# Will this change to a Trainium2 kernel pass its check?

The kernel runs 4 model parts in a row (eva02, gmlpl, whispd, pythia410) on the 8 cores of one Trainium2 chip. It is written with Tile and Bass and kept as a source tree under src/, which a build step joins into one file. The check builds it, runs it in the instruction-level simulator with the race detector on, and compares the outputs with a reference. The source before the change passes.

## The change

~~~diff
--- a/src/eva02/ffn.py
+++ b/src/eva02/ffn.py
@@ -23,12 +23,15 @@
     s.keep(hid, a.pairs[pair], p.silu[i % 2])
     s.keep(st, w.hid, w.hst)
     return hid, st
+def normalize(env, s, w, mv_ready):
+    wait(env.nc.vector, mv_ready)
+    for i in range(w.n):
+        t = s.dve(env.nc.vector.tensor_scalar(out=w.hid[:, i, :], in0=w.hid[:, i, :], scalar1=w.mv[:, i, 0:1], scalar2=w.mv[:, i, 1:2], op0=Alu.subtract, op1=Alu.mult))
+    s.keep(t, w.mv)
+    return t
 def norm_hidden(env, s, p, k, w, mv_ready, banks, free=None):
     nc, a = env.nc, env.arena
-    wait(nc.vector, mv_ready)
-    for i in range(w.n):
-        t = s.dve(nc.vector.tensor_scalar(out=w.hid[:, i, :], in0=w.hid[:, i, :], scalar1=w.mv[:, i, 0:1], scalar2=w.mv[:, i, 1:2], op0=Alu.subtract, op1=Alu.mult))
-    s.keep(t, w.mv)
+    t = normalize(env, s, w, mv_ready)
     wait(nc.tensor, t, free)
     ready = []
     for j in range(c.FFK):
--- /dev/null
+++ b/src/eva02/pieces.py
@@ -0,0 +1,36 @@
+from concourse.mybir import ActivationFunctionType as Act
+from src.common.section import wait
+from src.common.warm import BANK
+from src.eva02 import config as c
+class Pieces:
+    def __init__(self, env, p, k, w):
+        self.env, self.nc, self.p, self.k, self.w = env, env.nc, p, k, w
+    def down(self, fill):
+        for j in range(c.FFK):
+            fill.add(lambda s, j=j: self.turn_hidden(s, j))
+        for i in range(self.w.n):
+            for h in range(2):
+                fill.add(lambda s, i=i, h=h: self.down_half(s, i, h))
+    def turn_hidden(self, s, j):
+        nc, p, w = self.nc, self.p, self.w
+        ps = self.env.arena.bank16(BANK, w.n * 128, c.FFW)
+        for i in range(w.n):
+            tr = nc.tensor.transpose(ps[:, i * 128:(i + 1) * 128], w.hid[:, i, j * c.FFW:(j + 1) * c.FFW], self.k.ident[:])
+        t = s.pe(tr)
+        wait(nc.scalar, t)
+        u = s.act(nc.scalar.activation(out=w.hidt[:, j, :], in_=ps, func=Act.Identity, scale=p.cols2("g_hid", j), bias=p.cols2("b_hid", j)))
+        s.keep(t, w.hid, self.k.ident)
+        s.keep(u, w.hidt, p.cols2.cols)
+        return u
+    def down_half(self, s, i, h):
+        nc, p, w, cols = self.nc, self.p, self.w, slice(h * 512, (h + 1) * 512)
+        ps = self.env.arena.bank(BANK)
+        for j in range(c.FFK):
+            mm = nc.tensor.matmul(ps, lhsT=w.hidt[:, j, i * 128:(i + 1) * 128], rhs=p.wdown[:, j, cols], start=j == 0, stop=j == c.FFK - 1)
+        t = s.pe(mm)
+        wait(nc.scalar, t)
+        u = s.act(nc.scalar.copy(w.part[:, i, cols], ps))
+        s.keep(t, w.hidt, p.wdown)
+        s.keep(u, w.part)
+        return u
+
--- a/src/eva02/steps.py
+++ b/src/eva02/steps.py
@@ -49,8 +49,9 @@
             free = cols.turn(env, k.ident, s)
             s.keep(free, cols.cols, env.arena.pairs[3])
 def pieces(env, n):
-    with Section(env, "pieces") as s:
-        env.fill.put(s, n)
+    if n:
+        with Section(env, "pieces") as s:
+            env.fill.put(s, n)
 def attend(env, pipe, rounds=None):
     with Section(env, "eva_attend") as s:
         pipe.use(s)
@@ -91,6 +92,12 @@
         used = {}
         for i in slots:
             used[i] = ffn.down_slot(env, s, p, w, i, i % 2, ready, used.get(i - 2))
+def norm_hidden(env, k, p, wave):
+    w = p.w[wave]
+    with Section(env, f"eva_norm_{wave}") as s:
+        done, mv = shared_stats.collect(env, s, k, w.st_all, w.mv, w.n, 6, c.EPS)
+        s.keep(done, env.arena.pairs[3])
+        s.keep(ffn.normalize(env, s, w, mv), w.hid)
 def finish(env, k, p, wave, pair, idle=0):
     with Section(env, f"eva_out_{wave}") as s:
         warm(env, s, k, idle)
--- /dev/null
+++ b/src/gmlpl/pieces.py
@@ -0,0 +1,39 @@
+from concourse.mybir import AluOpType as Alu
+from src.common.section import wait
+from src.common.warm import BANK
+from src.gmlpl import config as c
+class Pieces:
+    def __init__(self, env, p, k, w):
+        self.env, self.nc, self.p, self.k, self.w = env, env.nc, p, k, w
+    def output(self, fill):
+        for m in range(c.CK):
+            fill.add(lambda s, m=m: self.mix(s, m))
+        for i in range(self.w.n):
+            for h in range(2):
+                fill.add(lambda s, i=i, h=h: self.partial(s, i, h))
+    def mix(self, s, m):
+        nc, p, w = self.nc, self.p, self.w
+        t0, t1, last = w.tokens.start, w.tokens.stop, w.tiles[-1]
+        ps = self.env.arena.bank(BANK, t1 - t0)
+        nc.tensor.matmul(ps, lhsT=self.k.ones[:], rhs=p.bpos[:, t0:t1], start=True, stop=False)
+        for j in range(last + 1):
+            lo = max(t0, j * 128)
+            mm = nc.tensor.matmul(ps[:, lo - t0:], lhsT=p.v[j][:, m * 128:(m + 1) * 128], rhs=p.wt[:, j, lo:t1], start=False, stop=j == last)
+        t = s.pe(mm)
+        wait(nc.vector, t, s.bank7)
+        u = s.dve(nc.vector.tensor_tensor(out=w.u[:, m, :], in0=ps, in1=w.u[:, m, :], op=Alu.mult))
+        s.keep(t, *p.v[:last + 1], p.wt, p.bpos, self.k.ones)
+        s.keep(u, w.u)
+        return u
+    def partial(self, s, i, h):
+        nc, p, w, cols = self.nc, self.p, self.w, slice(h * 384, (h + 1) * 384)
+        ps = self.env.arena.bank(BANK, 384)
+        for m in range(c.CK):
+            mm = nc.tensor.matmul(ps, lhsT=w.u[:, m, i * 128:(i + 1) * 128], rhs=p.wout[:, m, cols], start=m == 0, stop=m == c.CK - 1)
+        t = s.pe(mm)
+        wait(nc.scalar, t)
+        u = s.act(nc.scalar.copy(w.part[:, i, cols], ps))
+        s.keep(t, w.u, p.wout)
+        s.keep(u, w.part)
+        return u
+
--- a/src/gmlpl/plan.py
+++ b/src/gmlpl/plan.py
@@ -7,6 +7,7 @@
     def __init__(self, env, k):
         a, s = env.arena, env.src
         t = a["front"].take
+        env.gmlp_weights = a["front"].at
         self.win = t("g_win", [128, c.KT, 2, c.CH])
         self.wout = t("g_wout", [128, c.CK, c.D])
         self.wpos = t("g_wpos", [128, c.TILES, c.TOKENS])
--- a/src/gmlpl/steps.py
+++ b/src/gmlpl/steps.py
@@ -32,6 +32,12 @@
 def project_main(env, k, p, wave):
     with Section(env, f"gmlp_main_{wave}") as s:
         s.keep(project.main_half(env, s, p, p.w[wave], (2, 3, 4)), *env.arena.pairs[1:3])
+def norm_gate(env, k, p, wave):
+    w = p.w[wave]
+    with Section(env, f"gmlp_norm_{wave}") as s:
+        done, mv = shared_stats.collect(env, s, k, w.st_all, w.mv, w.n, 6, c.EPS)
+        s.keep(done, env.arena.pairs[3])
+        spatial.norm_gate(env, s, p, w, mv)
 def mix(env, k, p, wave, idle=0):
     w, pairs = p.w[wave], env.arena.pairs
     with Section(env, f"gmlp_mix_{wave}") as s:
--- a/src/pythia410/attention.py
+++ b/src/pythia410/attention.py
@@ -38,7 +38,7 @@
     wait(nc.vector, e)
     wait(nc.vector, s.dve(nc.vector.reciprocal(p.sum[:], p.sum[:])))
     u = s.dve(nc.vector.tensor_scalar(out=p.p[:], in0=p.p[:], scalar1=p.sum[:], scalar2=None, op0=Alu.mult))
-    warm(env, s, k, 12)
+    env.fill.put(s, 2) or warm(env, s, k, 12)
     pt, pn = env.arena.bank16(banks[1], n), env.arena.bank16(banks[2], n, 1)
     wait(nc.tensor, u)
     t0 = s.pe(nc.tensor.transpose(pt, p.p[:, 0:c.PAST], k.ident[:n, :n]))
--- a/src/pythia410/cache.py
+++ b/src/pythia410/cache.py
@@ -1,11 +1,12 @@
 from concourse.mybir import AluOpType as Alu
 from src.common.section import wait
 from src.pythia410 import config as c
+CHUNKS = range(c.B // c.CHUNK)
 def turn_keys(env, s, p, k, chunks, banks, free=None):
     nc = env.nc
     done = []
     for n, i in enumerate(chunks):
-        kc = p.kc[i % c.RING]
+        kc = p.kc[i]
         ps = env.arena.bank16(banks[n % len(banks)], c.CHUNK * 128).rearrange("p (b s) -> p b s", b=c.CHUNK)
         wait(nc.tensor, free if n < len(banks) else done[n - len(banks)])
         for b in range(c.CHUNK):
--- a/src/pythia410/config.py
+++ b/src/pythia410/config.py
@@ -12,7 +12,6 @@
 ROT = 8
 EPS = 1e-5
 CHUNK = 8
-RING = 3
 SHARDS = {
     "pythia410_w_q": (None, ALL8), "pythia410_w_k": (None, ALL8), "pythia410_w_v": (None, ALL8),
     "pythia410_b_q": (ALL8,), "pythia410_b_k": (ALL8,), "pythia410_b_v": (ALL8,),
--- a/src/pythia410/load.py
+++ b/src/pythia410/load.py
@@ -3,19 +3,19 @@
     past = env.src(f"pythia410_{name}_past")
     return [(tile, tile[:, (0 if name == "k" else first):(n if name == "k" else first + n), h * c.HD:(h + 1) * c.HD], past[first:first + n, h].rearrange("b s e -> s b e")) for h in range(2)]
 def keys(env, p, stream, chunks, after=None):
-    stream.load(*[piece(env, "k", p.kc[i % c.RING], i * c.CHUNK, c.CHUNK) for i in chunks], after=after)
+    stream.load(*[piece(env, "k", p.kc[i], i * c.CHUNK, c.CHUNK) for i in chunks], after=after)
 def values(env, p, stream, after=None):
     stream.load(*[piece(env, "v", p.vc, i, c.B // 2) for i in (0, c.B // 2)], after=after)
-def weights(env, p, stream, after=None):
+def by_k(env, n):
+    return env.src("pythia410_w_" + n).rearrange("(k p) n -> p k n", p=128)
+def attention_weights(env, p, stream, after=None):
     s = env.src
-    by_k = lambda n: s("pythia410_w_" + n).rearrange("(k p) n -> p k n", p=128)
     small = p.cols.loads() + [(p.cs, p.cs[:, i, :], env.ins["pythia410_" + n][0].partition_broadcast(c.B)) for i, n in enumerate(("cos", "sin"))]
     small += [(p.bqkv, p.bqkv[:, i, :], s("pythia410_b_" + n).unsqueeze(0)) for i, n in enumerate(("q", "k", "v"))]
-    stream.load(
-        small,
-        [(p.wqkv, p.wqkv[:, :, i, :], by_k(n)) for i, n in enumerate(("q", "k", "v"))],
-        [(p.wup, p.wup[:], by_k("up"))],
-        [(p.wdown, p.wdown[:], by_k("down"))],
-        [(p.wo, p.wo[:], s("pythia410_w_o"))],
-        [(p.brow[i], p.brow[i][:], s("pythia410_b_" + n).unsqueeze(0)) for i, n in enumerate(("o", "down"))], after=after)
+    stream.load(small, [(p.wqkv, p.wqkv[:, :, i, :], by_k(env, n)) for i, n in enumerate(("q", "k", "v"))], [(p.wo, p.wo[:], s("pythia410_w_o"))], after=after)
+def ffn_weights(env, p, stream, after=None):
+    s = env.src
+    stream.load([(p.wup, p.wup[:], by_k(env, "up"))], [(p.wdown, p.wdown[:], by_k(env, "down"))], after=after)
+def rows(env, p, stream):
+    stream.load([(p.brow[i], p.brow[i][:], env.src("pythia410_b_" + n).unsqueeze(0)) for i, n in enumerate(("o", "down"))])
 
--- a/src/pythia410/plan.py
+++ b/src/pythia410/plan.py
@@ -5,31 +5,44 @@
 class Plan:
     def __init__(self, env, k):
         a, s = env.arena, env.src
-        t = a["wave_b"].take
-        self.kt = t("p_kt", [128, c.B, c.KEYS])
-        self.kc = [t(f"p_kc{i}", [128, c.CHUNK, c.COLS]) for i in range(c.RING)]
-        self.qd = a["wave_a"].take("p_qd", [128, c.B, 2 * c.B])
+        zone = a["wave_a"]
+        zone.rewind()
+        self.kt = zone.take("p_kt", [128, c.B, c.KEYS])
+        self.kc = [zone.take(f"p_kc{i}", [128, c.CHUNK, c.COLS]) for i in range(c.B // c.CHUNK)]
+        assert zone.at <= env.block_diagonal
+        zone.rewind(env.block_diagonal)
+        self.qd = zone.take("p_qd", [128, c.B, 2 * c.B])
         a["front"].rewind()
-        t = a["front"].take
-        self.vc = t("p_vc", [128, c.B, c.COLS])
+        self.vc = a["front"].take("p_vc", [128, c.B, c.COLS])
+        self.brow = [a["front"].take(f"p_brow{i}", [1, c.D]) for i in range(2)]
+        assert a["front"].at <= env.gmlp_weights
+        zone = a["side"]
+        zone.rewind()
+        t = zone.take
         self.wqkv = t("p_wqkv", [128, c.KT, 3, c.COLS])
         self.wo = t("p_wo", [128, c.D])
-        self.wup = t("p_wup", [128, c.KT, c.FF])
-        self.wdown = t("p_wdown", [128, c.FK, c.D])
         self.bqkv = t("p_bqkv", [1, 3, c.COLS])
         self.cs = t("p_cs", [c.B, 2, c.ROT])
         self.tab = t("p_tab", [c.B, 2, 4, c.ROT])
-        self.hid = t("p_hid", [128, c.FK, c.B])
         self.ha = t("p_ha", [128, c.KT, c.B])
         self.hm = t("p_hm", [128, c.KT, c.B])
-        self.ln = NormBuffers(a["front"], "p_ln", c.B, c.D, k.power)
         vec = [(n, s("pythia410_" + n), 128) for n in ("g_a", "b_a", "g_m", "b_m", "b_up")]
-        self.cols = Columns(env, a["front"], "p", 6, vec)
-        a["wave_a"].rewind()
-        t = a["wave_a"].take
-        self.brow = [t(f"p_brow{i}", [1, c.D]) for i in range(2)]
+        self.cols = Columns(env, zone, "p", 6, vec)
+        assert zone.at <= env.whisp_kept
+        zone.rewind(env.whisp_outputs)
+        self.wup = t("p_wup", [128, c.KT, c.FF])
+        self.wdown = t("p_wdown", [128, c.FK, c.D])
+        self.hid = t("p_hid", [128, c.FK, c.B])
+        zone = a["main"]
+        zone.rewind(env.main_free)
+        t = zone.take
+        self.part = t("p_part", [c.B, c.D])
+        self.land = t("p_land", [c.B, 1, c.D])
+        assert zone.at <= env.whisp_y[0]
+        zone.rewind(env.whisp_y[1])
         self.x = t("p_x", [c.B, c.D])
         self.xn = t("p_xn", [c.B, c.D])
+        self.ln = NormBuffers(zone, "p_ln", c.B, c.D, k.power)
         self.rt = t("p_rt", [c.B, 4, 4, c.ROT], F32)
         self.qkv = t("p_qkv", [c.B, 3, c.COLS])
         self.vt = t("p_vt", [128, c.B])
@@ -40,8 +53,6 @@
         self.pn = t("p_pn", [1, 2 * c.B])
         self.new = t("p_new", [128, c.B], F32)
         self.mixt = t("p_mixt", [128, c.B])
-        self.part = t("p_part", [c.B, c.D])
-        self.land = t("p_land", [c.B, 1, c.D])
         self.yown = t("p_yown", [c.OWN, c.D])
         self.y = t("p_y", [c.B, c.D])
 
--- a/src/pythia410/project.py
+++ b/src/pythia410/project.py
@@ -54,7 +54,7 @@
         mm = nc.tensor.matmul(ps, lhsT=p.ha[:, kt, :], rhs=p.wqkv[:, kt].rearrange("p a n -> p (a n)"), start=False, stop=kt == c.KT - 1)
     t = s.pe(mm)
     s.keep(t, p.ha, p.wqkv, p.bqkv, k.ones)
-    warm(env, s, k, 8)
+    env.fill.put(s, 2) or warm(env, s, k, 8)
     heads = ps[:, 0:256].rearrange("p (h e) -> p h e", h=4)
     out = p.qkv[:, 0:2, :].rearrange("p a (h e) -> p (a h) e", h=2)
     lo, hi = heads[:, :, 0:n], heads[:, :, n:2 * n]
--- a/src/pythia410/steps.py
+++ b/src/pythia410/steps.py
@@ -9,11 +9,10 @@
 def tokens(env, k, p, y, idle=0):
     with Section(env, "pythia_in") as s:
         warm(env, s, k, idle)
-        t = p.cols.turn(env, k.ident, s)
         u = project.enter(env, s, p, k, y, 0)
-        warm(env, s, k, 16)
+        env.fill.put(s, 3) or warm(env, s, k, 16)
         prime(env, s, k, Act.Gelu_apprx_tanh)
-        ha, hm = project.activations(env, s, p, k, (4, 6), u, t)
+        ha, hm = project.activations(env, s, p, k, (4, 6), u)
         got = project.qkv(env, s, p, k, 2, ha)
         u, v = attention.place(env, s, p, k, 4, got, ha)
         hid = output.up(env, s, p, 3, hm)
--- a/src/schedule.py
+++ b/src/schedule.py
@@ -9,10 +9,12 @@
 from src.eva02 import load as eload
 from src.eva02 import steps as eva
 from src.eva02.attention import Pipeline
+from src.eva02.pieces import Pieces as EvaPieces
 from src.eva02.plan import Plan as EvaPlan
 from src.gmlpl import config as gc
 from src.gmlpl import load as gload
 from src.gmlpl import steps as gmlp
+from src.gmlpl.pieces import Pieces as GmlpPieces
 from src.gmlpl.plan import Plan as GmlpPlan
 from src.pythia410 import cache as pcache
 from src.pythia410 import config as pc
@@ -25,10 +27,9 @@
 from src.whispd import steps as whisp
 from src.whispd.plan import Plan as WhispPlan
 from src.whispd.source import Source
-ZONES = (("const", 1792), ("front", 43520), ("main", 22528), ("wave_a", 33856), ("wave_b", 44288), ("side", 58496), ("link", 8192))
+ZONES = (("const", 1792), ("front", 43520), ("main", 22528), ("wave_a", 33920), ("wave_b", 44288), ("side", 58496), ("link", 8192))
 ORDERED = {mybir.EngineType.PE, mybir.EngineType.Activation, mybir.EngineType.DVE, mybir.EngineType.Pool}
 TO_DRAM = "R (b a) d -> S b (R a) d"
-CHUNKS = list(range(pc.B // pc.CHUNK))
 def program(env, k, stream, e, g, w, q):
     ea, eb, ga, gb = e.w["a"], e.w["b"], g.w["a"], g.w["b"]
     pa, pb = Pipeline(env, e, k, "a", 2), Pipeline(env, e, k, "b", 2)
@@ -95,29 +96,33 @@
     with meet(env, "a", w.mg[:]) as m:
         whisp.self_attend(env, k, w)
         m.gather(w.mix[:], STATS)
-    eva.pieces(env, 6)
-    assert not env.fill.left
-    with meet(env, "b", eb.land[:]) as m:
-        eva.down(env, k, e, "b", [0])
-        wload.output_weights(env, w, stream, "co")
-        eva.down(env, k, e, "b", [1, 2])
-        m.scatter(eb.part[:], a=16)
+    eva.pieces(env, len(env.fill.left))
+    wload.output_weights(env, w, stream, "co")
+    pload.attention_weights(env, q, stream)
+    eva.norm_hidden(env, k, e, "b")
+    EvaPieces(env, e, k, eb).down(env.fill)
     with meet(env, "a", w.pays[:], env.y1[0:2]) as m:
         whisp.cross_attend(env, k, w)
         m.scatter(w.pay[:], "R (S a) n -> S a R n", a=wc.OWN)
         gmlp.finish(env, k, g, "a", ea.out, 1)
         m.gather(ga.out[:], TO_DRAM, a=16)
+    with meet(env, "b", eb.land[:]) as m:
+        eva.pieces(env, len(env.fill.left))
+        m.scatter(eb.part[:], a=16)
     gmlp.store(env, ga)
+    pload.keys(env, q, stream, pcache.CHUNKS, after=w.fm)
+    pload.values(env, q, stream)
+    pload.rows(env, q, stream)
     with meet(env, "a", w.xn[:]) as m:
         whisp.join(env, k, w, idle=6)
         m.gather(w.xn2[:], whisp.TO_ALL)
+    pload.ffn_weights(env, q, stream)
     pcache.clear(env, q)
     with meet(env, "b", gb.rows[:], env.y0[2:5]) as m:
         eva.finish(env, k, e, "b", 1)
         gmlp.norm_rows(env, g, "b", eb.out)
         m.gather(gb.xn[:], SPREAD, a=16)
         m.gather(eb.out[:], TO_DRAM, a=16)
-    pload.keys(env, q, stream, CHUNKS[:3], after=w.cmixt)
     with meet(env, "a", w.land[:, 0, :]) as m:
         whisp.feed_forward(env, k, w, idle=6)
         m.scatter(w.pd[:], whisp.TO_OWNERS, a=wc.OWN)
@@ -129,26 +134,25 @@
         whisp.finish(env, k, w, idle=6)
         m.gather(w.y2own[:], whisp.TO_ALL)
     gmlp.project_main(env, k, g, "b")
-    pythia.turn_keys(env, k, q, CHUNKS[:3])
-    pload.keys(env, q, stream, CHUNKS[3:])
-    with meet(env, "b", gb.land[:]) as m:
-        gmlp.mix(env, k, g, "b")
-        gmlp.partials(env, k, g, "b")
-        m.scatter(gb.part[:], a=16)
-    pload.weights(env, q, stream)
-    pload.values(env, q, stream)
+    pythia.turn_keys(env, k, q, pcache.CHUNKS[:3])
+    gmlp.norm_gate(env, k, g, "b")
+    eva.columns(env, k, q.cols)
     pcache.tables(env, q)
-    pythia.turn_keys(env, k, q, CHUNKS[3:])
+    pythia.turn_keys(env, k, q, pcache.CHUNKS[3:])
+    GmlpPieces(env, g, k, gb).output(env.fill)
     with meet(env, "a", q.land[:, 0, :]) as m:
         pythia.tokens(env, k, q, w.y)
         m.scatter(q.part[:], whisp.TO_OWNERS, a=pc.OWN)
-    with meet(env, "b", env.y1[2:4]) as m:
-        gmlp.finish(env, k, g, "b", eb.out, 1)
-        m.gather(gb.out[:], TO_DRAM, a=16)
+    with meet(env, "b", gb.land[:]) as m:
+        eva.pieces(env, len(env.fill.left))
+        m.scatter(gb.part[:], a=16)
     whisp.store(env, w)
     with meet(env, "a", q.y[:]) as m:
         pythia.finish(env, k, q, idle=8)
         m.gather(q.yown[:], whisp.TO_ALL)
+    with meet(env, "b", env.y1[2:4]) as m:
+        gmlp.finish(env, k, g, "b", eb.out, 1)
+        m.gather(gb.out[:], TO_DRAM, a=16)
     gmlp.store(env, gb)
     pythia.store(env, q)
 def run(tc, ins, outs):
@@ -159,7 +163,9 @@
     with tc.manual_schedule(engines=ORDERED):
         k = Constants(env, env.arena["const"])
         stream, env.fill = Stream(env), Fill(env)
-        e, g, w = EvaPlan(env, k), GmlpPlan(env, k), WhispPlan(env, k)
+        e, g = EvaPlan(env, k), GmlpPlan(env, k)
+        env.block_diagonal = env.arena["wave_a"].end - 9216
+        w = WhispPlan(env, k)
         q = PythiaPlan(env, k)
         program(env, k, stream, e, g, w, q)
 
--- a/src/whispd/cross_attention.py
+++ b/src/whispd/cross_attention.py
@@ -34,7 +34,11 @@
         for i in range(c.ST):
             mm = nc.tensor.matmul(out[:, h, :], lhsT=p.cpt[h % 2][:, i, :], rhs=p.cv[:, i, h * 64:(h + 1) * 64], start=i == 0, stop=i == c.ST - 1)
         valued.append(s.pe(mm))
-    scores(0), scores(1), turn(0), scores(2), values(0), turn(1), values(1), turn(2), values(2)
+    scores(0), scores(1)
+    env.fill.put(s, 2)
+    turn(0), scores(2), values(0), turn(1)
+    env.fill.put(s, 1)
+    values(1), turn(2), values(2)
     wait(nc.vector, expd)
     r = s.dve(nc.vector.reciprocal(p.sum[:], stats[:, 3:6]))
     wait(nc.vector, r, valued[-1])
--- a/src/whispd/plan.py
+++ b/src/whispd/plan.py
@@ -8,6 +8,7 @@
         t = a["side"].take
         self.wckv = t("w_wckv", [128, c.KT, 2, c.COLS])
         self.wqkv = t("w_wqkv", [128, c.KT, 3, c.COLS])
+        env.whisp_kept = a["side"].at
         self.wcq = t("w_wcq", [128, c.KT, c.COLS])
         self.wup = t("w_wup", [128, c.KT, c.FF])
         self.wdown = t("w_wdown", [128, c.FK, c.D])
@@ -23,7 +24,7 @@
         a["side"].rewind(at)
         self.hi = t("w_hi", [c.T, c.D])
         self.lo = t("w_lo", [c.T, c.D])
-        at = a["side"].at
+        at = env.whisp_outputs = a["side"].at
         self.mem = t("w_mem", [128, c.ST, c.D])
         self.memt = t("w_memt", [128, c.KT, c.SRC])
         end = a["side"].at
@@ -52,6 +53,7 @@
         self.xn2 = t("w_xn2", [c.OWN, c.D])
         at = zone.at
         self.y = t("w_y", [c.T, c.D])
+        env.whisp_y = at, zone.at
         zone.rewind(at)
         self.xb = t("w_xb", [c.T, c.D])
         self.xn = t("w_xn", [c.T, c.D])
@@ -70,7 +72,8 @@
         self.ol = t("w_ol", [c.OWN, c.D])
         self.fm = t("w_fm", [c.OWN, 4, 24], F32)
         zone = env.arena["wave_a"]
-        t, start = zone.take, zone.at
+        t, start = zone.take, env.block_diagonal
+        zone.rewind(start)
         self.mg = t("w_mg", [c.HALF, 8, c.COLS])
         zone.rewind(start)
         self.cp = [t(f"w_cp{h}", [c.T, c.SRC]) for h in range(2)]
--- a/src/whispd/steps.py
+++ b/src/whispd/steps.py
@@ -31,13 +31,14 @@
         ps = a.pair(0, 384, c.T)
         ticks = back(env, s, k, ps, c.T, p.mixt, p.wo, p.brow[0], [(k.ident[:c.T, :c.T], p.xb)], u)
         s.keep(ticks[-1], p.mixt, p.wo, p.brow[0], p.xb, k.ones)
-        warm(env, s, k, 9)
         t, low = norm_sum(env, s, p.ln[1], ps, ticks, p.hi, p.lo, p.xn)
+        env.fill.put(s, 3) or warm(env, s, k, 9)
         ready = turn(env, s, p, k, p.xn, p.ht, (4, 6), "g_c", "b_c", t)
         s.keep(ready, p.xn)
         prime(env, s, k, Act.Exp)
         qs = heads_t(env, s, p, p.q, p.wcq, p.ht, (2, 3), "b_cq", 0.125, ready=ready)
         s.keep(s.now("pe"), p.wcq, p.ht)
+        env.fill.put(s, 1)
         cross_attention.attend(env, s, p, k, [qs, low])
 def join(env, k, p, idle=0):
     a = env.arena
~~~

## Review

The diff reroutes work through env.fill and the pieces sections in src/schedule.py, and places tiles from env.main_free in src/pythia410/plan.py. What does program order look like around each fill.put and meet, and where does the run function set up arena zones?

~~~text
$ cat -n src/schedule.py | sed -n '28,107p'
28	ZONES = (("const", 1792), ("front", 43520), ("main", 22528), ("wave_a", 33856), ("wave_b", 44288), ("side", 58496), ("link", 8192))
29	ORDERED = {mybir.EngineType.PE, mybir.EngineType.Activation, mybir.EngineType.DVE, mybir.EngineType.Pool}
30	TO_DRAM = "R (b a) d -> S b (R a) d"
31	CHUNKS = list(range(pc.B // pc.CHUNK))
32	def program(env, k, stream, e, g, w, q):
33	    ea, eb, ga, gb = e.w["a"], e.w["b"], g.w["a"], g.w["b"]
34	    pa, pb = Pipeline(env, e, k, "a", 2), Pipeline(env, e, k, "b", 2)
35	    e.cols2.clear(env)
36	    w.cols.clear(env)
37	    eload.first(env, e, stream)
38	    wload.mask(env, w)
39	    eload.second(env, e, stream)
40	    wload.source(env, w, stream)
41	    eva.project(env, k, e)
42	    eva.columns(env, k, e.cols2, w.cols)
43	    Source(env, w, k, env.fill)
44	    eload.third(env, e, stream)
45	    with meet(env, "a", ea.land[:]) as m:
46	        eva.attend(env, pa)
47	        m.scatter(ea.part[:], a=16)
48	    k.select(env)
49	    with meet(env, "a", ea.rows[:]) as m:
50	        eva.attend(env, pb, 3)
51	        eva.own_rows(env, k, e, "a", pb)
52	        m.gather(ea.xn[:], SPREAD, a=16)
53	    with meet(env, "b", eb.land[:]) as m:
54	        eva.attend(env, pb)
55	        m.scatter(eb.part[:], a=16)
56	    with meet(env, "a", ea.st_all[:]) as m:
57	        eva.gate(env, k, e, "a", idle=4)
58	        m.gather(ea.st_rows[:], STATS)
59	    gload.weights(env, g, stream, after=ea.ht)
60	    with meet(env, "b", eb.rows[:]) as m:
61	        eva.own_rows(env, k, e, "b", 2)
62	        m.gather(eb.xn[:], SPREAD, a=16)
63	    with meet(env, "a", ea.land[:]) as m:
64	        eva.down(env, k, e, "a")
65	        m.scatter(ea.part[:], a=16)
66	    wload.attention_weights(env, w, stream, after=ea.mv)
67	    eva.gate(env, k, e, "b", [0])
68	    with meet(env, "a", ga.rows[:], env.y0[0:2]) as m:
69	        eva.finish(env, k, e, "a", 2, idle=6)
70	        gmlp.norm_rows(env, g, "a", ea.out)
71	        m.gather(ga.xn[:], SPREAD, a=16)
72	        m.gather(ea.out[:], TO_DRAM, a=16)
73	    eva.gate(env, k, e, "b", [1])
74	    gmlp.ahead(env, k, g)
75	    with meet(env, "a", ga.st_all[:]) as m:
76	        gmlp.project_in(env, k, g, "a", main=False, idle=6)
77	        m.gather(ga.st_rows[:], STATS)
78	    wload.ffn_weights(env, w, stream, after=ga.ht)
79	    wenter.residual_rows(env, w)
80	    eva.store(env, ea)
81	    gmlp.project_main(env, k, g, "a")
82	    with meet(env, "b", eb.st_all[:]) as m:
83	        eva.gate(env, k, e, "b", [2])
84	        m.gather(eb.st_rows[:], STATS)
85	    with meet(env, "a", w.land[:, 0, :], ga.land[:]) as m:
86	        gmlp.mix(env, k, g, "a", idle=4)
87	        m.scatter(g.part3[:], whisp.TO_OWNERS, a=wc.OWN)
88	        gmlp.partials(env, k, g, "a")
89	        m.scatter(ga.part[:], a=16)
90	    with meet(env, "a", w.xb[:]) as m:
91	        whisp.enter_rows(env, k, w, g.bout, 0, idle=6)
92	        m.gather(w.y1[:], whisp.TO_ALL)
93	    eva.pieces(env, 2)
94	    wload.output_weights(env, w, stream, "o")
95	    with meet(env, "a", w.mg[:]) as m:
96	        whisp.self_attend(env, k, w)
97	        m.gather(w.mix[:], STATS)
98	    eva.pieces(env, 6)
99	    assert not env.fill.left
100	    with meet(env, "b", eb.land[:]) as m:
101	        eva.down(env, k, e, "b", [0])
102	        wload.output_weights(env, w, stream, "co")
103	        eva.down(env, k, e, "b", [1, 2])
104	        m.scatter(eb.part[:], a=16)
105	    with meet(env, "a", w.pays[:], env.y1[0:2]) as m:
106	        whisp.cross_attend(env, k, w)
107	        m.scatter(w.pay[:], "R (S a) n -> S a R n", a=wc.OWN)
~~~

Lines 93 to 107 show the wave b down projection of eva ran in its own meet before cross_attend; the diff queues it as fill pieces. The lines up to 107 did not reach the run function. What follows to the end of src/schedule.py, in particular the order of keys, values, weights, the gate of gmlp wave b and the zone creation?

~~~text
$ cat -n src/schedule.py | sed -n '108,170p'
108	        gmlp.finish(env, k, g, "a", ea.out, 1)
109	        m.gather(ga.out[:], TO_DRAM, a=16)
110	    gmlp.store(env, ga)
111	    with meet(env, "a", w.xn[:]) as m:
112	        whisp.join(env, k, w, idle=6)
113	        m.gather(w.xn2[:], whisp.TO_ALL)
114	    pcache.clear(env, q)
115	    with meet(env, "b", gb.rows[:], env.y0[2:5]) as m:
116	        eva.finish(env, k, e, "b", 1)
117	        gmlp.norm_rows(env, g, "b", eb.out)
118	        m.gather(gb.xn[:], SPREAD, a=16)
119	        m.gather(eb.out[:], TO_DRAM, a=16)
120	    pload.keys(env, q, stream, CHUNKS[:3], after=w.cmixt)
121	    with meet(env, "a", w.land[:, 0, :]) as m:
122	        whisp.feed_forward(env, k, w, idle=6)
123	        m.scatter(w.pd[:], whisp.TO_OWNERS, a=wc.OWN)
124	    eva.store(env, eb)
125	    with meet(env, "b", gb.st_all[:]) as m:
126	        gmlp.project_in(env, k, g, "b", main=False)
127	        m.gather(gb.st_rows[:], STATS)
128	    with meet(env, "a", w.y[:]) as m:
129	        whisp.finish(env, k, w, idle=6)
130	        m.gather(w.y2own[:], whisp.TO_ALL)
131	    gmlp.project_main(env, k, g, "b")
132	    pythia.turn_keys(env, k, q, CHUNKS[:3])
133	    pload.keys(env, q, stream, CHUNKS[3:])
134	    with meet(env, "b", gb.land[:]) as m:
135	        gmlp.mix(env, k, g, "b")
136	        gmlp.partials(env, k, g, "b")
137	        m.scatter(gb.part[:], a=16)
138	    pload.weights(env, q, stream)
139	    pload.values(env, q, stream)
140	    pcache.tables(env, q)
141	    pythia.turn_keys(env, k, q, CHUNKS[3:])
142	    with meet(env, "a", q.land[:, 0, :]) as m:
143	        pythia.tokens(env, k, q, w.y)
144	        m.scatter(q.part[:], whisp.TO_OWNERS, a=pc.OWN)
145	    with meet(env, "b", env.y1[2:4]) as m:
146	        gmlp.finish(env, k, g, "b", eb.out, 1)
147	        m.gather(gb.out[:], TO_DRAM, a=16)
148	    whisp.store(env, w)
149	    with meet(env, "a", q.y[:]) as m:
150	        pythia.finish(env, k, q, idle=8)
151	        m.gather(q.yown[:], whisp.TO_ALL)
152	    gmlp.store(env, gb)
153	    pythia.store(env, q)
154	def run(tc, ins, outs):
155	    env = Env(tc, ins, outs, ZONES)
156	    nc = env.nc
157	    env.y0 = nc.dram_tensor("y0_all", [ec.SLOTS, 128, ec.D], dt.bfloat16)
158	    env.y1 = nc.dram_tensor("y1_all", [gc.TILES, 128, gc.D], dt.bfloat16)
159	    with tc.manual_schedule(engines=ORDERED):
160	        k = Constants(env, env.arena["const"])
161	        stream, env.fill = Stream(env), Fill(env)
162	        e, g, w = EvaPlan(env, k), GmlpPlan(env, k), WhispPlan(env, k)
163	        q = PythiaPlan(env, k)
164	        program(env, k, stream, e, g, w, q)
~~~

The diff rewinds zones to env.main_free, env.block_diagonal, env.whisp_outputs and env.whisp_y[1], bounds one by env.whisp_kept, and takes tiles by name. Where in src are zones rewound or marked, and which byte sizes does each take line show?

~~~text
$ grep -rnE 'rewind|main_free|\.end\b|\.at\b' src
src/gmlpl/plan.py:26:            a["wave_" + w].rewind()
src/common/arena.py:9:        self.nc, self.name, self.start, self.end, self.at, self.high = nc, name, start, end, start, start
src/common/arena.py:15:        assert self.at + size <= self.end, f"zone {self.name}: {name} needs {size} bytes, {self.end - self.at} left"
src/common/arena.py:16:        tensor = self.nc.alloc_sbuf_tensor_at(name, list(shape), dtype, offset=self.at)
src/common/arena.py:17:        self.at += size
src/common/arena.py:18:        self.high = max(self.high, self.at)
src/common/arena.py:20:    def rewind(self, to=None):
src/common/arena.py:21:        self.at = self.start if to is None else to
src/common/arena.py:36:        self.zones[name] = Zone(self.nc, name, self.zones[first].start, self.zones[last].end)
src/whispd/plan.py:20:        at = a["side"].at
src/whispd/plan.py:23:        a["side"].rewind(at)
src/whispd/plan.py:26:        at = a["side"].at
src/whispd/plan.py:29:        end = a["side"].at
src/whispd/plan.py:30:        a["side"].rewind(at)
src/whispd/plan.py:33:        assert a["side"].at == end
src/whispd/plan.py:43:        zone.rewind(env.main_free)
src/whispd/plan.py:45:        at = zone.at
src/whispd/plan.py:47:        zone.rewind(at)
src/whispd/plan.py:49:        zone.rewind(at)
src/whispd/plan.py:53:        at = zone.at
src/whispd/plan.py:55:        zone.rewind(at)
src/whispd/plan.py:73:        t, start = zone.take, zone.at
src/whispd/plan.py:75:        zone.rewind(start)
src/whispd/plan.py:77:        zone.rewind(start)
src/whispd/plan.py:80:        zone.rewind(start)
src/pythia410/plan.py:12:        a["front"].rewind()
src/pythia410/plan.py:28:        a["wave_a"].rewind()
src/eva02/plan.py:17:        a["front"].rewind()
src/eva02/plan.py:26:        env.main_free = a["main"].at
~~~

The order after line 107 was printed, zones are created in Env from ZONES, and the grep gives each rewind, with no rewind of front in src/gmlpl/plan.py. The diff puts vc and brow in front below env.gmlp_weights. Which tiles of eva lie in front, main and both waves, and at what offsets?

~~~text
$ cat -n src/eva02/plan.py | sed -n '1,75p'
1	from src.common.arena import BF16, F32
2	from src.common.columns import Columns
3	from src.common.norm import NormBuffers, STATS
4	from src.eva02 import config as c
5	class Plan:
6	    def __init__(self, env, k):
7	        a, s = env.arena, env.src
8	        t = a["front"].take
9	        self.x = [t(f"e_x{i}", [128, c.D]) for i in range(c.SLOTS)]
10	        self.xn = [t(f"e_xn{i}", [128, c.D]) for i in range(c.SLOTS)]
11	        self.ht = t("e_ht", [128, c.KT, c.TOKENS])
12	        self.wk, self.wq, self.wv = (t(f"e_w{n}", [128, c.KT, c.COLS]) for n in "kqv")
13	        self.cs = t("e_cs", [128, 2, c.SLOTS, 32])
14	        self.csx = t("e_csx", [128, 2, c.SLOTS, 128])
15	        self.raw = t("e_rawk", [128, c.TOKENS])
16	        self.ln1 = [NormBuffers(a["front"], f"e_ln1_{i}", 128, c.D, k.power) for i in range(c.SLOTS)]
17	        a["front"].rewind()
18	        self.wgu = t("e_wgu", [128, c.KT, 2, c.FF])
19	        self.wdown = t("e_wdown", [c.FFW, c.FFK, c.D])
20	        t = a["main"].take
21	        self.brow = [None, t("e_brow1", [1, c.D])]
22	        self.bgu = t("e_bgu", [1, 2, c.FF])
23	        self.silu = [t(f"e_silu{i}", [128, c.FF]) for i in range(2)]
24	        vec = [(n, s("eva02_" + n), 128) for n in ("g_m", "b_m")] + [(n, s("eva02_" + n), c.FFW) for n in ("g_hid", "b_hid")]
25	        self.cols2 = Columns(env, a["main"], "e2", 6, vec)
26	        env.main_free = a["main"].at
27	        self.brow[0] = t("e_brow0", [1, c.D])
28	        self.cos = t("e_cos", [128, c.TOKENS])
29	        self.sin = t("e_sin", [128, c.TOKENS])
30	        self.rot = t("e_rot", [128, 128])
31	        self.turnsin = [t("e_turnsin0", [128, c.TOKENS]), t("e_turnsin1", [128, 384])]
32	        self.bq8 = t("e_bq8", [128, 1], F32)
33	        self.kk = t("e_kk", [128, c.TOKENS])
34	        self.v = t("e_v", [128, c.SLOTS, c.COLS])
35	        self.neg = [t(f"e_neg{i}", [128, 1], F32) for i in range(2)]
36	        self.sum = [t(f"e_sum{i}", [128, 1], F32) for i in range(2)]
37	        self.p = [t(f"e_p{i}", [128, c.TOKENS]) for i in range(2)]
38	        self.pt = [t(f"e_pt{i}", [128, c.TOKENS]) for i in range(2)]
39	        self.wo = t("e_wo", [128, c.D])
40	        self.w = {w: Wave(env, a["wave_" + w], k, w) for w in c.WAVES}
41	        self.cols = Columns(env, a["main"], "e", 2, [(n, s("eva02_" + n), 128) for n in ("g_a", "b_a", "b_q", "b_k", "b_v")])
42	class Wave:
43	    def __init__(self, env, zone, k, w):
44	        t, n, own = zone.take, len(c.WAVES[w]), c.own_rows(w)
45	        self.name, self.slots, self.own, self.n = w, c.WAVES[w], own, n
46	        self.land = t(f"e_land_{w}", [128, n, c.D])
47	        self.rows = t(f"e_rows_{w}", [128, n, c.D])
48	        self.ht = t(f"e_ht2_{w}", [128, c.KT, n * 128])
49	        self.part = t(f"e_part_{w}", [128, n, c.D])
50	        self.raw = t(f"e_raw_{w}", [128, n * 128])
51	        self.q = t(f"e_q_{w}", [128, n * 128])
52	        self.mixt = t(f"e_mixt_{w}", [128, n * 128])
53	        self.xo = t(f"e_xo_{w}", [own, c.D])
54	        self.x1 = t(f"e_x1_{w}", [own, c.D], F32)
55	        self.xn = t(f"e_xn2_{w}", [own, c.D])
56	        self.ln = NormBuffers(zone, f"e_ln2_{w}", own, c.D, k.power)
57	        self.hid = t(f"e_hid_{w}", [128, n, c.FF])
58	        self.hst = t(f"e_hst_{w}", [128, n, STATS], F32)
59	        self.st_rows = t(f"e_str_{w}", [n * STATS, 128], F32)
60	        self.st_all = t(f"e_sta_{w}", [n * STATS, 8, 128], F32)
61	        self.mv = t(f"e_mv_{w}", [128, n, 2], F32)
62	        self.hidt = t(f"e_hidt_{w}", [c.FFW, c.FFK, n * 128])
63	        self.out = env.arena["link"].take(f"e_out_{w}", [own, c.D])
~~~

The same grep points to line 26 of src/gmlpl/plan.py for the waves, and the diff records env.gmlp_weights here before win. Which gmlp tiles lie in front and at which offsets of wave_a and wave_b do the tiles of wave a and wave b lie?

~~~text
$ cat -n src/gmlpl/plan.py | sed -n '1,60p'
1	from concourse import bass
2	from src.common.arena import BF16, F32
3	from src.common.columns import Columns
4	from src.common.norm import NormBuffers, STATS
5	from src.gmlpl import config as c
6	class Plan:
7	    def __init__(self, env, k):
8	        a, s = env.arena, env.src
9	        t = a["front"].take
10	        self.win = t("g_win", [128, c.KT, 2, c.CH])
11	        self.wout = t("g_wout", [128, c.CK, c.D])
12	        self.wpos = t("g_wpos", [128, c.TILES, c.TOKENS])
13	        self.wt = t("g_wt", [128, c.TILES, c.TOKENS])
14	        self.gs = t("g_gs", [128, c.CH])
15	        self.bs = t("g_bs", [128, c.CH])
16	        self.v = [t(f"g_v{i}", [128, c.CH]) for i in range(c.TILES)]
17	        t = a["link"].take
18	        self.bv = t("g_bv", [1, c.CH])
19	        self.bpos = t("g_bpos", [1, c.TOKENS])
20	        self.bout = t("g_bout", [1, c.D])
21	        me = env.rank_on(env.nc.sync)
22	        vec = [(n, s("gmlpl_" + n + "0"), 128) for n in ("g_a", "b_a")]
23	        vec += [("b_u", env.ins["gmlpl_b_in0"][bass.ds(me * c.CH, c.CH)], 128)]
24	        self.cols = Columns(env, a["link"], "g", 6, vec)
25	        for w in c.WAVES:
26	            a["wave_" + w].rewind()
27	        self.w = {w: Wave(env, a["wave_" + w], k, w) for w in c.WAVES}
28	        self.part3 = a["wave_a"].take("g_part3", [96, c.D])
29	class Wave:
30	    def __init__(self, env, zone, k, w):
31	        t, n = zone.take, len(c.WAVES[w])
32	        self.name, self.tiles, self.n = w, c.WAVES[w], n
33	        self.tokens = slice(self.tiles[0] * 128, self.tiles[-1] * 128 + 128)
34	        self.part = t(f"g_part_{w}", [128, n, c.D])
35	        self.xn = t(f"g_xn_{w}", [c.OWN, c.D])
36	        self.out = t(f"g_out_{w}", [c.OWN, c.D])
37	        self.ln = NormBuffers(zone, f"g_ln_{w}", c.OWN, c.D, k.power)
38	        self.rows = t(f"g_rows_{w}", [128, n, c.D])
39	        self.ht = t(f"g_ht_{w}", [128, c.KT, n * 128])
40	        self.land = t(f"g_land_{w}", [128, n, c.D])
41	        self.u = t(f"g_u_{w}", [128, c.CK, n * 128])
42	        self.vst = t(f"g_vst_{w}", [128, n, STATS], F32)
43	        self.st_rows = t(f"g_str_{w}", [n * STATS, 128], F32)
44	        self.st_all = t(f"g_sta_{w}", [n * STATS, 8, 128], F32)
45	        self.mv = t(f"g_mv_{w}", [128, n, 2], F32)
~~~

The grep shows src/whispd/plan.py rewinding side, main and wave_a at several marks; the diff exports whisp_kept, whisp_outputs and whisp_y from that file. Which tiles of whisp lie above and below each mark, and which of them outlive the moment when pythia loads there?

~~~text
$ cat -n src/whispd/plan.py | sed -n '1,80p'
1	from src.common.arena import BF16, F32
2	from src.common.columns import Columns
3	from src.common.norm import NormBuffers
4	from src.whispd import config as c
5	class Plan:
6	    def __init__(self, env, k):
7	        a, s = env.arena, env.src
8	        t = a["side"].take
9	        self.wckv = t("w_wckv", [128, c.KT, 2, c.COLS])
10	        self.wqkv = t("w_wqkv", [128, c.KT, 3, c.COLS])
11	        self.wcq = t("w_wcq", [128, c.KT, c.COLS])
12	        self.wup = t("w_wup", [128, c.KT, c.FF])
13	        self.wdown = t("w_wdown", [128, c.FK, c.D])
14	        self.ckt = [t(f"w_ckt{g}", [n, c.SRC]) for g, (_, n) in enumerate(c.GROUPS)]
15	        self.cv = t("w_cv", [128, c.ST, c.COLS])
16	        self.bv = t("w_bv", [1, 2, c.COLS])
17	        self.brow = [t(f"w_brow{i}", [1, c.D]) for i in range(3)]
18	        self.mask = t("w_mask", [c.T, c.T])
19	        self.pay = t("w_pay", [c.T, c.PAY], F32)
20	        at = a["side"].at
21	        self.pd = t("w_pd", [c.T, c.D])
22	        self.y2own = t("w_y2own", [c.OWN, c.D])
23	        a["side"].rewind(at)
24	        self.hi = t("w_hi", [c.T, c.D])
25	        self.lo = t("w_lo", [c.T, c.D])
26	        at = a["side"].at
27	        self.mem = t("w_mem", [128, c.ST, c.D])
28	        self.memt = t("w_memt", [128, c.KT, c.SRC])
29	        end = a["side"].at
30	        a["side"].rewind(at)
31	        self.wo = t("w_wo", [128, c.KT, c.D])
32	        self.wco = t("w_wco", [128, c.KT, c.D])
33	        assert a["side"].at == end
34	        self.hid = t("w_hid", [128, c.FK, c.T])
35	        self.land = t("w_land", [c.T, 1, c.D])
36	        vec = [(n, s("whispd_" + n), 128) for n in ("g_a", "b_a", "g_c", "b_c", "g_m", "b_m", "b_up")]
37	        for n in ("b_q", "b_k", "b_cq", "b_ck"):
38	            vec += [(f"{n}{g}", env.ins["whispd_" + n][x:x + m], m) for g, (x, m) in enumerate(c.GROUPS)]
39	        self.cols = Columns(env, a["side"], "w", 6, vec)
40	        self.tokens(env, k)
41	    def tokens(self, env, k):
42	        zone = env.arena["main"]
43	        zone.rewind(env.main_free)
44	        t = zone.take
45	        at = zone.at
46	        self.mix = t("w_mix", [c.HALF, c.COLS])
47	        zone.rewind(at)
48	        self.pays = t("w_pays", [c.OWN, 8, c.PAY], F32)
49	        zone.rewind(at)
50	        self.x0 = t("w_x0", [c.OWN, c.D])
51	        self.y1 = t("w_y1", [c.OWN, c.D])
52	        self.xn2 = t("w_xn2", [c.OWN, c.D])
53	        at = zone.at
54	        self.y = t("w_y", [c.T, c.D])
55	        zone.rewind(at)
56	        self.xb = t("w_xb", [c.T, c.D])
57	        self.xn = t("w_xn", [c.T, c.D])
58	        self.ln = [NormBuffers(zone, f"w_ln{i}", n, c.D, k.power) for i, n in enumerate((c.T, c.T, c.OWN))]
59	        self.ht = t("w_ht", [128, c.KT, c.T])
60	        self.q = [t(f"w_q{g}", [n, c.T]) for g, (_, n) in enumerate(c.GROUPS)]
61	        self.kt = [t(f"w_kt{g}", [n, c.T]) for g, (_, n) in enumerate(c.GROUPS)]
62	        self.v = t("w_v", [c.T, c.COLS])
63	        self.neg = t("w_neg", [c.T, c.HEADS], F32)
64	        self.sum = t("w_sum", [c.T, c.HEADS], F32)
65	        self.p = t("w_p", [c.HALF, c.HEADS, c.T])
66	        self.pt = t("w_pt", [c.T, c.HEADS, c.HALF])
67	        self.mixt = t("w_mixt", [128, c.KT, c.T])
68	        self.cmixt = t("w_cmixt", [128, c.KT, c.OWN])
69	        self.oh = t("w_oh", [c.OWN, c.D])
70	        self.ol = t("w_ol", [c.OWN, c.D])
71	        self.fm = t("w_fm", [c.OWN, 4, 24], F32)
72	        zone = env.arena["wave_a"]
73	        t, start = zone.take, zone.at
74	        self.mg = t("w_mg", [c.HALF, 8, c.COLS])
75	        zone.rewind(start)
76	        self.cp = [t(f"w_cp{h}", [c.T, c.SRC]) for h in range(2)]
77	        zone.rewind(start)
78	        self.cmix = t("w_cmix", [c.OWN, 2, c.D])
79	        self.cpt = [t(f"w_cpt{h}", [128, c.ST, c.T]) for h in range(2)]
80	        zone.rewind(start)
~~~

The plans show p_kt over gmlp wave a, p_vc over e_wgu, p_wqkv over w_wckv, p_wup and p_wdown from the start of w_wo on, and p_x past w_y. Open hazards are those overlays, bank 7 between pieces, and clearing or loading order of q.cols. Which src/common lines define Section, Fill, Stream, Meet and warm?

~~~text
$ grep -rnE '^class |^def |^    def |bank7|^BANK' src/common
src/common/norm.py:5:def chunks(n, most=512):
src/common/norm.py:10:class NormBuffers:
src/common/norm.py:11:    def __init__(self, zone, name, rows, n, power):
src/common/norm.py:17:def power(env, s, x, eps, power, ready):
src/common/norm.py:22:def row_stats(env, s, buf, src, eps, ready=None):
src/common/norm.py:37:def row_apply(env, s, buf, out, src, ready, free=None):
src/common/norm.py:43:def row_norm(env, s, bufs, jobs, eps):
src/common/warm.py:2:BANK = 7
src/common/warm.py:3:def warm(env, s, k, n):
src/common/warm.py:7:    wait(env.nc.tensor, s.bank7)
src/common/warm.py:13:def prime(env, s, k, func):
src/common/warm.py:15:class Fill:
src/common/warm.py:16:    def __init__(self, env):
src/common/warm.py:18:    def add(self, work):
src/common/warm.py:20:    def put(self, s, n=1):
src/common/warm.py:23:            wait(self.env.nc.tensor, s.bank7)
src/common/warm.py:25:            s.bank7 = [s.bank7, t]
src/common/section.py:3:class Line:
src/common/section.py:4:    def __init__(self, tc, name, step=1):
src/common/section.py:6:    def mark(self, inst):
src/common/section.py:11:    def now(self):
src/common/section.py:13:def flat(ticks):
src/common/section.py:19:def wait(engine, *ticks):
src/common/section.py:26:class Section:
src/common/section.py:27:    def __init__(self, env, name):
src/common/section.py:29:        self.lines, self.kept, self.bank7 = env.lines, {}, None
src/common/section.py:30:    def __enter__(self):
src/common/section.py:36:    def __exit__(self, *error):
src/common/section.py:44:    def pe(self, inst):
src/common/section.py:46:    def act(self, inst):
src/common/section.py:48:    def dve(self, inst):
src/common/section.py:50:    def pool(self, inst):
src/common/section.py:52:    def now(self, name):
src/common/section.py:54:    def keep(self, ticks, *tensors):
src/common/arena.py:7:class Zone:
src/common/arena.py:8:    def __init__(self, nc, name, start, end):
src/common/arena.py:10:    def take(self, name, shape, dtype=BF16):
src/common/arena.py:20:    def rewind(self, to=None):
src/common/arena.py:22:class Arena:
src/common/arena.py:23:    def __init__(self, nc, zones):
(75 lines in all)
~~~

The grep puts Section at line 26 of src/common/section.py and the fill put at line 20 of src/common/warm.py, where the engine waits on s.bank7. How does a section order its instructions after earlier users of the kept tensors and of bank 7?

~~~text
$ cat -n src/common/section.py | sed -n '1,62p'
1	from collections import namedtuple
2	Tick = namedtuple("Tick", "line n")
3	class Line:
4	    def __init__(self, tc, name, step=1):
5	        self.sem, self.step, self.n = tc.alloc_semaphore(name), step, 0
6	    def mark(self, inst):
7	        inst.then_inc(self.sem, self.step)
8	        self.n += self.step
9	        return Tick(self, self.n)
10	    @property
11	    def now(self):
12	        return Tick(self, self.n)
13	def flat(ticks):
14	    for t in ticks:
15	        if isinstance(t, (list, tuple)) and not isinstance(t, Tick):
16	            yield from flat(t)
17	        elif t is not None:
18	            yield t
19	def wait(engine, *ticks):
20	    top = {}
21	    for t in flat(ticks):
22	        if t.n > top.get(t.line, 0):
23	            top[t.line] = t.n
24	    for line, n in top.items():
25	        engine.wait_ge(line.sem, n)
26	class Section:
27	    def __init__(self, env, name):
28	        self.env, self.name, self.done = env, name, {}
29	        self.lines, self.kept, self.bank7 = env.lines, {}, None
30	    def __enter__(self):
31	        for line in self.lines.values():
32	            line.n = 0
33	        self.guard = self.env.tc.tile_critical(name=self.name, done=self.done)
34	        self.guard.__enter__()
35	        return self
36	    def __exit__(self, *error):
37	        if error[0] is None:
38	            for (_, line), (tensor, n) in self.kept.items():
39	                self.done.setdefault((line.sem, n), []).append(tensor[:])
40	            for line in self.lines.values():
41	                if line.n:
42	                    self.done.setdefault((line.sem, line.n), [])
43	        return self.guard.__exit__(*error)
44	    def pe(self, inst):
45	        return self.lines["pe"].mark(inst)
46	    def act(self, inst):
47	        return self.lines["act"].mark(inst)
48	    def dve(self, inst):
49	        return self.lines["dve"].mark(inst)
50	    def pool(self, inst):
51	        return self.lines["pool"].mark(inst)
52	    def now(self, name):
53	        return self.lines[name].now
54	    def keep(self, ticks, *tensors):
55	        for tick in flat([ticks]):
56	            for tensor in tensors:
57	                key = tensor.name, tick.line
58	                if tick.n > self.kept.get(key, (None, 0))[1]:
59	                    self.kept[key] = tensor, tick.n
~~~

A section hands kept tensors to Tile with semaphore and count, lines 36-43, and put waits on PE for s.bank7. The diff loads keys with after=w.fm before join, loads q.cols before pcache.clear, and loads wup and wdown over the bytes of wo and wco after join. Where is after consumed, where are fm and wco used, and what is cleared where?

~~~text
$ grep -rnE 'after\)|after is|if after|after=None|\.fm\b|wco\b|\.clear\(|def clear|def loads|memset|\.cmix\b|\.cpt\b' src
src/gmlpl/load.py:3:def weights(env, p, stream, after=None):
src/gmlpl/load.py:7:    stream.load([(p.wpos, p.wpos[:], s("gmlpl_w_pos0").rearrange("(i p) n -> p i n", p=128))], win, after=after)
src/schedule.py:35:    e.cols2.clear(env)
src/schedule.py:36:    w.cols.clear(env)
src/schedule.py:114:    pcache.clear(env, q)
src/common/stream.py:8:    def load(self, *groups, queue="sp", after=None):
src/common/stream.py:12:            if after is not None:
src/common/stream.py:22:                if after is not None:
src/common/constants.py:13:        nc.gpsimd.memset(self.ident32[:], 1.0)
src/common/constants.py:16:        nc.vector.memset(self.ones[:], 1.0)
src/common/constants.py:17:        nc.vector.memset(self.power[:], -0.5)
src/common/constants.py:23:                nc.vector.memset(wide[:], 0.0)
src/common/columns.py:13:    def clear(self, env):
src/common/columns.py:14:        env.nc.vector.memset(self.rows[:], 0.0)
src/common/columns.py:15:    def loads(self):
src/common/columns.py:23:            self.clear(env)
src/whispd/plan.py:32:        self.wco = t("w_wco", [128, c.KT, c.D])
src/whispd/plan.py:71:        self.fm = t("w_fm", [c.OWN, 4, 24], F32)
src/whispd/plan.py:78:        self.cmix = t("w_cmix", [c.OWN, 2, c.D])
src/whispd/plan.py:79:        self.cpt = [t(f"w_cpt{h}", [128, c.ST, c.T]) for h in range(2)]
src/whispd/steps.py:52:        ticks = back(env, s, k, ps, c.OWN, p.cmixt, p.wco, p.brow[1], [(mine, p.hi), (mine, p.lo)], u)
src/whispd/steps.py:53:        s.keep(ticks[-1], p.cmixt, p.wco, p.brow[1], p.hi, p.lo, k.own[c.OWN], k.ones)
src/whispd/load.py:11:def attention_weights(env, p, stream, after=None):
src/whispd/load.py:16:        [(p.brow[i], p.brow[i][:], s("whispd_b_" + n).unsqueeze(0)) for i, n in enumerate(("o", "co", "down"))], after=after)
src/whispd/load.py:17:def ffn_weights(env, p, stream, after=None):
src/whispd/load.py:18:    stream.load([(p.wup, p.wup[:], by_k(env, "up"))], [(p.wdown, p.wdown[:], by_k(env, "down"))], after=after)
src/whispd/load.py:20:    tile = {"o": p.wo, "co": p.wco}[name]
src/whispd/load.py:24:    nc.gpsimd.memset(p.mask[:], 0.0)
src/whispd/cross_attention.py:30:        copied.append(s.dve(nc.vector.tensor_copy(p.cpt[h % 2][:], pt)))
src/whispd/cross_attention.py:35:            mm = nc.tensor.matmul(out[:, h, :], lhsT=p.cpt[h % 2][:, i, :], rhs=p.cv[:, i, h * 64:(h + 1) * 64], start=i == 0, stop=i == c.ST - 1)
src/whispd/cross_attention.py:42:    s.keep(valued[-1], *p.q, *p.ckt, p.cv, *p.cp, *p.cpt, k.ident)
src/whispd/cross_attention.py:49:    view = lambda i, n: p.fm[:, i, :n * 12].rearrange("p (i j s) -> p i j s", i=n, j=4)
src/whispd/cross_attention.py:59:    wait(nc.vector, s.act(nc.scalar.activation(out=p.fm[:, 1, :], in_=p.fm[:, 1, :], func=Act.Exp)))
src/whispd/cross_attention.py:62:    dve(nc.vector.reciprocal(p.fm[:, 3, :12], p.fm[:, 2, :12]))
src/whispd/cross_attention.py:65:        share = p.fm[:, 1, i * 12:(i + 1) * 12].rearrange("p (j h) -> p j h", j=4).unsqueeze(3).to_broadcast([c.OWN, 4, 3, 64])
src/whispd/cross_attention.py:67:        t = s.dve(nc.vector.tensor_tensor(out=p.cmix[:, i, :].rearrange("p (j h e) -> p j h e", j=4, h=3), in0=heads, in1=share, op=Alu.mult))
src/whispd/cross_attention.py:69:    done = s.dve(nc.vector.tensor_tensor(out=p.cmix[:, 0, :], in0=p.cmix[:, 0, :], in1=p.cmix[:, 1, :], op=Alu.add))
src/whispd/cross_attention.py:70:    s.keep(done, p.pays, p.fm)
src/whispd/cross_attention.py:77:        tr = nc.tensor.transpose(ps[:, kt, :], p.cmix[:, 0, kt * 128:(kt + 1) * 128], k.ident[:c.OWN, :c.OWN])
src/whispd/cross_attention.py:81:    s.keep(t, p.cmix, k.ident)
(49 lines in all)
~~~

Line 52 of src/whispd/steps.py reads wco in the back projection, and src/whispd/cross_attention.py:49-70 is where fm is filled, but the grep did not show if that is inside join, nor the body of pcache.clear. What does src/common/stream.py do with after at lines 12 and 22 when the tile was not yet written?

~~~text
$ cat -n src/common/stream.py | sed -n '1,40p'
1	RING = 12
2	class Stream:
3	    def __init__(self, env, ring=RING):
4	        self.env = env
5	        self.sems = [env.tc.alloc_semaphore(f"load_{i}") for i in range(ring)]
6	        self.next = 0
7	        self.queues = {"sp": env.nc.sync, "act": env.nc.scalar}
8	    def load(self, *groups, queue="sp", after=None):
9	        issue = self.queues[queue]
10	        done = {}
11	        with self.env.tc.tile_critical(name="load", done=done):
12	            if after is not None:
13	                issue.keepalive_nop([issue.lower_ap(after[:])])
14	            for group in groups:
15	                sem = self.sems[self.next % len(self.sems)]
16	                self.next += 1
17	                count = 0
18	                for _, out, src in group:
19	                    issue.dma_start(out=out, in_=src).then_inc(sem, 16)
20	                    count += 16
21	                done[(sem, count)] = list({id(t): t[:] for t, _, _ in group}.values())
22	                if after is not None:
23	                    done[(sem, count)].append(after[:])
24	                    after = None
~~~

src/common/stream.py:1-24 shows after as a keepalive no-op that touches the tile, and a ring of 12 semaphores; the new loads of q have 3, 6, 2, 1 and 2 groups, 14 before the first consumer. Waiting for an unwritten fm stays open. What do the docs say of reusing a critical's done semaphore before its consumer waits?

~~~text
$ grep -rnE 'tile_critical|done=|keepalive_nop|critical.*semaphore|semaphore.*(reus|clear|reset)|(reus|clear|reset).*semaphore' docs
(library or docs, not printed)
~~~

docs/trainium-docs/programming-models/02-tile.md line 147 allows sections with done= to share a semaphore because values count from entry; the grep did not show concurrent use of one, so ring reuse stays open. The front and wave_a layouts need sizes: what are the dimension constants in the config files that decide the asserts at gmlp_weights and block_diagonal?

~~~text
$ grep -rnE '^(D|FF|FFW|FFK|KT|B|COLS|CH|CK|TILES|TOKENS|KEYS|SRC|ST|FK|T|PAST|HD|SLOTS)\b.* = ' src
src/gmlpl/config.py:2:D = 768
src/gmlpl/config.py:3:KT = D // 128
src/gmlpl/config.py:4:CH = 384
src/gmlpl/config.py:5:CK = CH // 128
src/gmlpl/config.py:7:TILES = 4
src/gmlpl/config.py:8:TOKENS = 128 * TILES
src/whispd/config.py:3:D = 768
src/whispd/config.py:4:KT = D // 128
src/whispd/config.py:5:T = 96
src/whispd/config.py:9:HD = 64
src/whispd/config.py:10:COLS = HEADS * HD
src/whispd/config.py:12:SRC = 768
src/whispd/config.py:13:ST = SRC // 128
src/whispd/config.py:14:FF = 384
src/whispd/config.py:15:FK = FF // 128
src/pythia410/config.py:2:D = 1024
src/pythia410/config.py:3:KT = D // 128
src/pythia410/config.py:4:B = 48
src/pythia410/config.py:6:HD = 64
src/pythia410/config.py:7:COLS = 128
src/pythia410/config.py:8:PAST = 128
src/pythia410/config.py:9:KEYS = PAST + 1
src/pythia410/config.py:10:FF = 512
src/pythia410/config.py:11:FK = FF // 128
src/build.py:13:SRC = Path(__file__).resolve().parent
src/eva02/config.py:2:SLOTS = len(ORDER)
src/eva02/config.py:3:TOKENS = 128 * SLOTS
src/eva02/config.py:4:D = 1024
src/eva02/config.py:5:KT = D // 128
src/eva02/config.py:7:HD = 64
src/eva02/config.py:8:COLS = HEADS * HD
src/eva02/config.py:9:FF = 336
src/eva02/config.py:10:FFK, FFW = 3, 112
~~~

The last grep gave the sizes: front holds 10752+6144=16896 bytes of eva weights against 12288+4096=16384 for p_vc and p_brow, and wave_a holds 12384+12288=24672 below 24704. Bank 7 inside cross_attend, ring reuse and the early fm no-op stay open. Does the changed kernel pass the check?

## Verdict

1. The change moves pythia tiles to front, side, main and wave_a, loads them earlier, and queues wave b projections as bank 7 pieces.
2. Front: p_vc and p_brow take 16384 bytes; the gmlp mark is 16896, so g_win and later tiles stay intact. Values and rows load after the eva pieces that read e_wdown are flushed.
3. wave_a: p_kt and p_kc end at 24672, the block starts at 33920-9216=24704. cmix and cpt need 5376 bytes. The key load follows gmlp.store(ga).
4. Side: wup, wdown and hid take 16768 bytes over the 18432 of wo and wco. The wco reader is src/whispd/steps.py:52, and the diff loads after join; wckv and wqkv are likely finished before their reload.
5. Main: part and land take 4096 of 4608 bytes; the remainder starts past w_y.
6. Pieces: put waits for s.bank7, which accumulates earlier ticks (src/common/warm.py:20-25), and wait takes the maximum per line (src/common/section.py:19-25). That orders hidt and u before their PE readers and bank reuse; kept tensors pass to Tile between sections.
7. Open: 14 load groups on 12 ring semaphores before a consumer, the no-op on fm before join likely writes it, the body of pcache.clear, NormBuffers size in main, and banks inside cross_attend. Each is likely harmless. The weightiest, ring reuse, likely comes out ordered.

Forecast: passes.

## The check

~~~text
tile_stack_eva02_gmlpl_whispd_pythia410.py: 50 modules, 2447 lines
Relative error of output 0 in the simulator: 5.332e-03
Relative error of output 1 in the simulator: 6.440e-03
Relative error of output 2 in the simulator: 7.941e-03
Relative error of output 3 in the simulator: 8.376e-03
1 passed
~~~

## What the pass rests on

The check passed, with relative errors from 5.332e-03 to 8.376e-03, so the hazards left open did not fire in this run. Side bytes are shared by w_wco and p_wdown, and program order separates them. Does the kernel fail when the feed-forward weights of pythia are loaded before join?

The place of pload.ffn_weights after the join meet guards w_wco. Measured from env.whisp_outputs, w_wo takes 0 to 9216 and w_wco 9216 to 18432, while p_wdown takes 8192 to 16384. The back projection at src/whispd/steps.py:52 reads w_wco. With the load traced before join, Tile orders the DMA ahead of that read, so the projection finds bytes last written through p_wdown, and the check of reads should reject them.

~~~diff
--- a/src/schedule.py
+++ b/src/schedule.py
@@ -113,10 +113,10 @@
     pload.keys(env, q, stream, pcache.CHUNKS, after=w.fm)
     pload.values(env, q, stream)
     pload.rows(env, q, stream)
+    pload.ffn_weights(env, q, stream)
     with meet(env, "a", w.xn[:]) as m:
         whisp.join(env, k, w, idle=6)
         m.gather(w.xn2[:], whisp.TO_ALL)
-    pload.ffn_weights(env, q, stream)
     pcache.clear(env, q)
     with meet(env, "b", gb.rows[:], env.y0[2:5]) as m:
         eva.finish(env, k, e, "b", 1)
~~~

Bad read: the simulator stops in the join section at a matmul that reads w_wco, with a message that its bytes potentially conflict with p_wdown; the build itself succeeds.

~~~text
tile_stack_eva02_gmlpl_whispd_pythia410.py: 50 modules, 2447 lines
E   concourse.bass_interp.WorkerFailure: Worker process crashed during simulation: 1 (exit code 1), 2 (exit code 1), 4 (exit code 1), 5 (exit code 1), 6 (exit code 1), 7 (exit code 1), 8 (exit code 1)
E   Worker 1 raised RuntimeError: Attempt to read data for sbuf tensor timed_kernel/w_wco_274 (id: 174) accessed memory that's potentially conflicting with
E     - timed_kernel/p_wdown_335 (debug: Some(OpDebugInfo(OpDebugInfoData { op_name: None, tensorizer_id: None, filename: Some("tile_stack_eva02_gmlpl_whispd_pythia410.py"), lineno: Some(102), bass_funcname: Some("common_arena__Zone.take"), kernel_name: Some("test_tile_stack_eva02_gmlpl_whispd_pythia410:timed_kernel"), 
E    [len(self.mem_ids) = 254]
E   caused by RuntimeError: in instruction I-2757: OpDebugInfo(OpDebugInfoData { op_name: None, tensorizer_id: None, filename: Some("tile_stack_eva02_gmlpl_whispd_pythia410.py"), lineno: Some(1984), bass_funcname: Some("whispd_block__back"), kernel_name: Some("test_tile_stack_eva02_gmlpl_whispd_pythia410:timed_kernel"), 
E   (The other workers' errors are in this exception's `raised`, and on stderr.)
1 failed
~~~

## Why

The changed kernel passed, with relative errors from 5.332e-03 to 8.376e-03. In the side zone, src/pythia410/plan.py rewinds to env.whisp_outputs, so p_wup shares bytes with w_wo, and p_wdown with w_wo and w_wco. In src/schedule.py, pload.ffn_weights stands after the join meet, behind the back projection at src/whispd/steps.py:52 that reads w_wco. With the load moved before that meet, worker 1 stopped in the function back: the read of w_wco met memory potentially conflicting with p_wdown. That run bears out this one placement. The runs do not isolate the overlays in front, wave_a and main, the bank 7 order, the reuse of the 12 load semaphores or the no-op on w_fm. In these runs, loading p_wdown before the last read of w_wco failed, and loading it after that read held.

Read before the verdict: src/schedule.py:28-107, src/schedule.py:108-170, src/eva02/plan.py:1-75, src/gmlpl/plan.py:1-60, src/whispd/plan.py:1-80, src/common/section.py:1-62, src/common/stream.py:1-40.
